# Will this change to a Trainium2 kernel pass its check?

The kernel runs 3 model parts in a row (lintf, moonenc, read2) on the 8 cores of one Trainium2 chip. It is written with Tile and Bass and kept as a source tree under src/, which a build step joins into one file. The check builds it, runs it in the instruction-level simulator with the race detector on, and compares the outputs with a reference. The source before the change passes.

## The change

~~~diff
--- a/src/common/arena.py
+++ b/src/common/arena.py
@@ -61,7 +61,8 @@
 }
 READ_W = {
     **rows(139776, ("r_wd1", [96, 8, 576], BF)),
-    **rows(196096, ("r_wd0", [96, 8, 576], BF), ("r_gu", [96, 6, 2, 192], BF)),
+    **rows(196096, ("r_wd0", [96, 8, 576], BF)),
+    **rows(133120, ("r_gu", [96, 6, 2, 192], BF)),
 }
 READ = {
     **rows(
--- a/src/lintf/front.py
+++ b/src/lintf/front.py
@@ -68,7 +68,7 @@
         attend.turn(e, 1)
         attend.mix(e, 2)
         attend.turn(e, 2)
-        warm.fill(e, 7, 20, last=True)
+        warm.fill(e, 7, 10, last=True)
 def run(e):
     with exchange.meet(e, [e.sb("mix_r")]) as cc:
         section(e)
--- a/src/moonenc/handover.py
+++ b/src/moonenc/handover.py
@@ -14,14 +14,14 @@
     with exchange.meet(e, [sb("m_hT_all")], stream="features") as cc:
         with e.tc.tile_critical(name="handover", done=done):
             fold.half(e, 0)
-            warm.claim(e, done, 3, 6)
+            warm.claim(e, done, 6)
             warm.fill(e, 6, 10)
             e.dve.wait_ge(s("f_y"), 1)
             norm.to_features(e, sb("y0")[:, 0:416], sb("m_hT")[:], sb("m_ga")[:, 0, :], 2, s("f_ln"), 0)
             fold.half(e, 1)
             evac.table(e, mybir.ActivationFunctionType.Exp).then_inc(s("f_spare"), 1)
-            table.claim(e, done, *units, banks=[4, 5, 6, 7])
-            table.flips(e, *units, banks=[4, 5, 6, 7])
-            warm.fill(e, 3, 6, last=True)
+            table.claim(e, done, *units, banks=[4, 5])
+            table.flips(e, *units, banks=[4, 5])
+            warm.fill(e, 6, 6, last=True)
         layer.gather_features(cc, e)
 
--- a/src/moonenc/layer.py
+++ b/src/moonenc/layer.py
@@ -51,7 +51,7 @@
             warm.fill(e, 2, 8, last=True)
         exchange.scatter(cc, sb("m_mix_r")[:], sb("m_mixT")[:], "R p (S t) -> S p R t", block=True)
     return n
-def block(e, layer, x, loads, n, mid, units, y0_all=None):
+def block(e, layer, x, loads, n, mid, units):
     s, sb, last = e.sem, e.sb, layer == C.LAYERS - 1
     out = sb("m_y") if last else sb("m_x")
     got = sb("y1_all") if last else sb("m_hT_all")
@@ -68,9 +68,7 @@
     done[(s("b_spare"), 1)] = [sb("spare")[:], sb("power")[:]]
     if not last:
         done[(s("b_ln"), chain)] += [sb("m_x")[:], sb("m_ga")[:], sb("m_hT")[:]]
-    with exchange.meet(e, [got] if y0_all is None else [got, y0_all], sems=2) as cc:
-        if y0_all is not None:
-            exchange.gather(cc, y0_all[:, :], sb("y0")[:], "R p c -> S (R p) c", slot=1)
+    with exchange.meet(e, [got]) as cc:
         with e.tc.tile_critical(name="moon_block", done=done):
             e.sp.wait_ge(s("b_o"), 1)
             n = stream.feed(e, done, loads, n)
--- a/src/read2/run.py
+++ b/src/read2/run.py
@@ -6,9 +6,12 @@
         gate.section(e)
         exchange.gather(cc, sb("r_hidT_all")[:], sb("r_hidT")[:], "R p m t -> S p R m t")
     down.run(e)
-def after(e):
+def after(e, y0_all, outs):
     sb = e.sb
-    with exchange.meet(e, [sb("r_o"), sb("r_mls")], sems=2) as cc:
+    with exchange.meet(e, [sb("r_o"), sb("r_mls"), y0_all], sems=3) as cc:
+        exchange.gather(cc, y0_all[:, :], sb("y0")[:], "R p c -> S (R p) c", slot=2)
+        e.sp.dma_start(outs[1][:, :].rearrange("(r p) f -> p r f", p=96), sb("y1_all")[:])
+        e.sp.dma_start(outs[0][:, :], y0_all[:, :])
         readout.section(e)
         exchange.gather(cc, sb("r_mls")[:], sb("r_ml")[:], "R p k -> S p R k", slot=1)
         exchange.gather(cc, sb("r_o")[:], sb("r_send")[:], "R p f -> S p R f")
--- a/src/schedule.py
+++ b/src/schedule.py
@@ -23,12 +23,10 @@
         handover.run(e, (5, 7))
         consts.moon(e)
         n = layer.attention(e, [*moonenc.out(ins, 0), *moonenc.down(ins, 0), *table[6:10]], n, (12, 2))
-        n = layer.block(e, 0, e.sb("y0"), [*moonenc.qkv(ins, 1), *read2.gains(ins)], n, (14, 3), (17, 8), y0_all)
-        n = layer.attention(e, [*moonenc.out(ins, 1), *moonenc.up(ins, 1), *moonenc.down(ins, 1), *table[10:12]], n, (25, 0))
+        n = layer.block(e, 0, e.sb("y0"), [*moonenc.qkv(ins, 1), *moonenc.out(ins, 1), *read2.gains(ins), *table[10:12]], n, (14, 3), (17, 8))
+        n = layer.attention(e, [*moonenc.up(ins, 1), *moonenc.down(ins, 1)], n, (25, 0))
         n = layer.block(e, 1, e.sb("m_x"), [*read2.gate(ins), *read2.down(ins)], n, (25, 3), (28, 2))
         read2_run.before(e)
-        nc.sync.dma_start(outs[0][:, :], y0_all[:, :])
-        nc.sync.dma_start(outs[1][:, :].rearrange("(r p) f -> p r f", p=96), e.sb("y1_all")[:])
-        read2_run.after(e)
+        read2_run.after(e, y0_all, outs)
         nc.sync.dma_start(outs[2][:, :], e.sb("r_out")[:])
 
~~~

## Review

The diff moves r_gu from the row at 196096 to offset 133120 in src/common/arena.py, among other edits. This look reads that file to learn which tiles share the bytes from 133120 on and how rows assigns offsets: who else lies at r_gu's new place?

~~~text
$ cat -n src/common/arena.py | sed -n '1,80p'
1	from concourse import mybir
2	BF, F32 = mybir.dt.bfloat16, mybir.dt.float32
3	SIZE = 212480
4	def rows(at, *specs):
5	    out = {}
6	    for name, shape, dtype in specs:
7	        n = 2 if dtype is BF else 4
8	        for d in shape[1:]:
9	            n *= d
10	        out[name] = (at, shape, dtype)
11	        at += n + 31 & ~31
12	    out["end"] = (at, None, None)
13	    return out
14	LINTF_FRONT = rows(
15	    55296,
16	    *((f"x{g}", [128, 2, 1024], BF) for g in range(3)),
17	    *((f"hn{i}", [128, 1024], BF) for i in range(6)),
18	    ("hT", [128, 8, 768], BF),
19	    ("wq", [128, 8, 128], BF), ("wk", [128, 8, 128], BF), ("wv", [128, 8, 128], BF),
20	    ("qz", [128, 2, 768], BF), ("kT", [128, 768], BF), ("vaug", [128, 6, 2, 65], BF),
21	    ("elu0", [128, 2, 256], F32), ("elu1", [128, 2, 256], F32),
22	    ("mixn", [128, 6, 128], BF), ("mixT", [128, 768], BF),
23	    ("in_st", [128, 6, 2, 6], F32), ("in_mv", [128, 6, 2], F32), ("den", [128, 4], F32),
24	)
25	LINTF_SCORES = rows(LINTF_FRONT["hn0"][0], *((f"sT{g}{h}", [128, 1408], BF) for g in range(2) for h in range(2)))
26	LINTF_MID = rows(
27	    116736,
28	    ("w_o", [128, 8, 1024], BF),
29	    ("w_mup", [128, 8, 512], BF), ("w_mdown", [128, 4, 1024], BF),
30	    ("h2T_a0", [128, 8, 8, 48], BF), ("h2T_a1", [128, 8, 8, 48], BF), ("hidT", [128, 4, 768], BF),
31	    ("yT0", [128, 8, 4, 96], BF), ("yT1", [128, 8, 4, 96], BF),
32	    ("yr0", [128, 8, 4, 96], BF), ("yr1", [128, 8, 4, 96], BF),
33	    ("mix_r", [128, 8, 96], BF),
34	    ("x_own", [96, 1024], BF), ("row", [96, 1024], BF), ("xb", [96, 1024], F32), ("res", [96, 1024], F32),
35	    ("h2n", [96, 1024], BF), ("h2T", [128, 2, 8, 48], BF),
36	)
37	LINTF_OUT = rows(LINTF_MID["h2n"][0], ("y0", [96, 1024], BF))
38	MOON_W = {
39	    **rows(116736, ("mw_up", [128, 4, 1664], BF), ("m_bdown", [96, 2, 416], BF), ("mw_qkv", [104, 4, 3, 52], BF)),
40	    **rows(133120, ("mw_o", [52, 8, 416], BF)),
41	    **rows(149504, ("mw_down", [128, 13, 416], BF)),
42	}
43	MOON = rows(
44	    161792,
45	    ("m_n", [96, 416], BF), ("m_hT", [104, 4, 96], BF), ("m_hT_all", [104, 4, 768], BF),
46	    ("m_qk", [128, 6, 2, 52], BF), ("m_rot", [128, 8, 3, 2, 16], F32),
47	    ("m_qkT", [128, 2, 768], BF), ("m_vaug", [128, 6, 53], BF), ("m_negm", [128, 6], BF), ("m_inv", [128, 6], F32), ("m_max", [128, 6, 2], F32),
48	    ("r_gm", [128, 576], BF), ("r_go", [128, 576], BF),
49	)
50	MOON_LATE = rows(
51	    180224,
52	    *((f"m_pT{k}", [128, 768], BF) for k in range(3)),
53	    ("m_mixn", [128, 6, 52], BF), ("m_mixT", [52, 768], BF), ("m_mix_r", [52, 8, 96], BF),
54	    ("m_hid", [128, 13, 96], BF), ("m_h2T", [128, 4, 96], BF),
55	)
56	MOON_X = rows(192512, ("m_x", [96, 416], F32), ("m_xb", [96, 416], F32))
57	MOON_OUT = rows(161792 + 832 + 768, ("y1_all", [96, 8, 416], BF), ("m_y", [96, 416], BF))
58	TABLE = {
59	    **rows(0, *((f"tab{k}", [128, 4, 576], BF) for k in range(12))),
60	    **rows(55296, *((f"tabT{k}", [128, 5, 512], BF) for k in range(12))),
61	}
62	READ_W = {
63	    **rows(139776, ("r_wd1", [96, 8, 576], BF)),
64	    **rows(196096, ("r_wd0", [96, 8, 576], BF), ("r_gu", [96, 6, 2, 192], BF)),
65	}
66	READ = {
67	    **rows(
68	        170880,
69	        ("r_x", [128, 576], BF), ("r_h", [128, 576], BF), ("r_hT6", [96, 6, 128], BF), ("r_a", [128, 192], F32),
70	        ("r_hid", [128, 192], BF), ("r_hidT", [96, 2, 128], BF), ("r_ss", [128, 2], F32),
71	    ),
72	    **rows(
73	        116736,
74	        *((f"r_p{k}", [128, 1024], BF) for k in range(2)), *((f"r_pT{k}", [128, 8, 128], BF) for k in range(2)),
75	        ("r_acc", [128, 576], F32), ("r_h2", [128, 576], BF), ("r_hT", [128, 5, 128], BF),
76	    ),
77	    **rows(149504, ("r_o", [128, 8, 576], BF), ("r_send", [128, 576], BF)),
78	    **rows(
79	        180224,
80	        ("r_hidT_all", [96, 8, 2, 128], BF), *((f"r_dg{k}", [128, 128], BF) for k in range(8)), ("r_out", [128, 576], BF),
~~~

Arena lines 26-37, 40 and 64 and the diff answer: r_gu at 133120 lies on mw_o (133120, 6656 bytes), while its old place from 205312 covered y0 at 206336. Hazards: r_gu over mw_o, early mw_o load, y0 and y1_all lifetime, exchange slots and waits, PSUM banks 3 and 6. The diff names exchange.meet with sems=3; where is it defined and what callers does it have?

~~~text
$ grep -rnE 'def (meet|gather|scatter|feed|claim|fill|flips|units|gains|out|qkv|gate)\b|exchange\.meet|warm\.(fill|claim)|y0_all|mw_o|r_gu|sb\("y0"\)' src
src/schedule.py:10:    y0_all = nc.dram_tensor("y0_all", [768, 1024], arena.BF)
src/schedule.py:26:        n = layer.block(e, 0, e.sb("y0"), [*moonenc.qkv(ins, 1), *read2.gains(ins)], n, (14, 3), (17, 8), y0_all)
src/schedule.py:30:        nc.sync.dma_start(outs[0][:, :], y0_all[:, :])
src/common/warm.py:1:def fill(e, bank, n, last=False):
src/common/warm.py:7:def claim(e, done, *banks):
src/common/arena.py:40:    **rows(133120, ("mw_o", [52, 8, 416], BF)),
src/common/arena.py:64:    **rows(196096, ("r_wd0", [96, 8, 576], BF), ("r_gu", [96, 6, 2, 192], BF)),
src/common/stream.py:2:def feed(e, done, loads, first, queue=None):
src/common/exchange.py:2:def meet(e, outs, sems=1, stream=None):
src/common/exchange.py:4:def gather(cc, out, src, pattern, slot=0):
src/common/exchange.py:7:def scatter(cc, out, src, pattern, slot=0, block=False):
src/moonenc/handover.py:11:        (s("f_y"), 2): [sb("y0")[:], sb("xb")[:], e.pairs[0][:]],
src/moonenc/handover.py:14:    with exchange.meet(e, [sb("m_hT_all")], stream="features") as cc:
src/moonenc/handover.py:17:            warm.claim(e, done, 3, 6)
src/moonenc/handover.py:18:            warm.fill(e, 6, 10)
src/moonenc/handover.py:20:            norm.to_features(e, sb("y0")[:, 0:416], sb("m_hT")[:], sb("m_ga")[:, 0, :], 2, s("f_ln"), 0)
src/moonenc/handover.py:25:            warm.fill(e, 3, 6, last=True)
src/moonenc/layer.py:23:    with exchange.meet(e, [sb("m_mix_r")]) as cc:
src/moonenc/layer.py:30:            warm.claim(e, done, 2)
src/moonenc/layer.py:45:            warm.fill(e, 2, 3)
src/moonenc/layer.py:51:            warm.fill(e, 2, 8, last=True)
src/moonenc/layer.py:54:def block(e, layer, x, loads, n, mid, units, y0_all=None):
src/moonenc/layer.py:60:        (s("b_o"), 1): [sb("m_mix_r")[:], sb("mw_o")[:]],
src/moonenc/layer.py:71:    with exchange.meet(e, [got] if y0_all is None else [got, y0_all], sems=2) as cc:
src/moonenc/layer.py:72:        if y0_all is not None:
src/moonenc/layer.py:73:            exchange.gather(cc, y0_all[:, :], sb("y0")[:], "R p c -> S (R p) c", slot=1)
src/moonenc/layer.py:82:            warm.claim(e, done, 2)
src/moonenc/layer.py:83:            warm.fill(e, 2, 4)
src/moonenc/layer.py:87:                warm.fill(e, 2, 10)
src/moonenc/layer.py:94:            warm.fill(e, 2, 34 if last else 12, last=True)
src/moonenc/mlp.py:7:    pipe.accumulate(e.pe, ps, [(e.sb("m_mix_r")[:, r, :], e.sb("mw_o")[:, r, :]) for r in range(8)]).then_inc(e.sem("b_o"), 1)
src/moonenc/plan.py:9:def qkv(ins, layer):
src/moonenc/plan.py:11:def out(ins, layer):
src/moonenc/plan.py:12:    return [("mw_o", ins["moonenc_w_o"][layer].rearrange("(r p) n -> p r n", p=52))]
src/read2/down.py:34:        warm.claim(e, done, 4)
src/read2/down.py:35:        warm.fill(e, 4, 14)
src/read2/down.py:38:        warm.fill(e, 4, 4, last=True)
src/read2/readout.py:54:def gather(e, g):
src/read2/readout.py:106:        warm.claim(e, done, 4)
src/read2/readout.py:107:        warm.fill(e, 4, 44, last=True)
(62 lines in all)
~~~

The search showed exchange.meet at src/common/exchange.py:2, and layer.py:60, where b_o at 1 frees m_mix_r and mw_o. The block call now carries the layer-1 mw_o load, while mlp.py:7 reads mw_o. This look reads src/moonenc/layer.py: where in block does the feed stand, and what does sp wait for before it?

~~~text
$ cat -n src/moonenc/layer.py | sed -n '1,80p'
1	from concourse import mybir
2	from src.common import evac, exchange, stream, warm
3	from src.moonenc import attend, config as C, mlp, norm, qkv
4	from src.read2 import table
5	ACTF = mybir.ActivationFunctionType
6	def attention(e, loads, n, units):
7	    s, sb, tiles = e.sem, e.sb, C.TILES
8	    done = {
9	        (s("a_qkv"), 2): [sb("m_hT_all")[:], sb("mw_qkv")[:]],
10	        (s("a_rot"), 4): [sb("m_rot")[:], sb("m_cos")[:], sb("m_sin")[:]],
11	        (s("a_qk_tp"), 2): [sb("m_qk")[:]],
12	        (s("a_qkT0"), 1): [], (s("a_qkT1"), 1): [], (s("a_s"), 2 * tiles): [],
13	        (s("a_max"), 3 * tiles): [e.pairs[0][:], sb("m_max")[:]],
14	        (s("a_sT"), tiles): [sb("m_qkT")[:], sb("m_negm")[:]],
15	        (s("a_p"), tiles): [e.pairs[1][:], e.pairs[2][:]],
16	        (s("a_mix"), tiles): [sb("m_vaug")[:], *(sb(f"m_pT{k}")[:] for k in range(3))],
17	        (s("a_mixn"), 4): [sb("m_inv")[:]],
18	        (s("a_mix_tp"), 2): [sb("m_mixn")[:]],
19	        (s("a_cp"), 2): [],
20	        (s("a_mixT0"), 1): [sb("m_mixT")[:], e.pairs[3][:]], (s("a_mixT1"), 1): [sb("m_mixT")[:], e.pairs[3][:]],
21	        (s("a_spare"), 1): [sb("spare")[:], sb("power")[:]],
22	    }
23	    with exchange.meet(e, [sb("m_mix_r")]) as cc:
24	        with e.tc.tile_critical(name="moon_attend", done=done):
25	            e.sp.wait_ge(s("a_qkv"), 2)
26	            n = stream.feed(e, done, loads, n)
27	            for b in (0, 1):
28	                qkv.project(e, b)
29	                qkv.rotate(e, b)
30	            warm.claim(e, done, 2)
31	            qkv.flip(e, 0)
32	            qkv.flip(e, 1)
33	            attend.rowmax(e, 0)
34	            for j in range(tiles):
35	                if j + 1 < tiles:
36	                    attend.rowmax(e, j + 1)
37	                attend.weights(e, j)
38	                if j == 5:
39	                    attend.divide(e, 0)
40	                if j > 0:
41	                    attend.mix(e, j - 1)
42	            attend.turn(e, 0)
43	            attend.mix(e, 5)
44	            attend.divide(e, 1)
45	            warm.fill(e, 2, 3)
46	            attend.turn(e, 1)
47	            evac.table(e, ACTF.Gelu_apprx_tanh).then_inc(s("a_spare"), 1)
48	            if units[1]:
49	                table.claim(e, done, *units, banks=[0, 1])
50	                table.flips(e, *units, banks=[0, 1])
51	            warm.fill(e, 2, 8, last=True)
52	        exchange.scatter(cc, sb("m_mix_r")[:], sb("m_mixT")[:], "R p (S t) -> S p R t", block=True)
53	    return n
54	def block(e, layer, x, loads, n, mid, units, y0_all=None):
55	    s, sb, last = e.sem, e.sb, layer == C.LAYERS - 1
56	    out = sb("m_y") if last else sb("m_x")
57	    got = sb("y1_all") if last else sb("m_hT_all")
58	    chain = 8 if last else 15
59	    done = {
60	        (s("b_o"), 1): [sb("m_mix_r")[:], sb("mw_o")[:]],
61	        (s("b_ln"), chain): [x[:], sb("m_st")[:], sb("m_mv")[:], sb("m_n")[:], sb("m_gm")[:], e.pairs[0][:]],
62	        (s("b_xb"), 1): [sb("m_bdown")[:]],
63	        (s("b_up"), 3): [sb("mw_up")[:], sb("m_h2T")[:]],
64	        (s("b_hid"), 3): [e.pairs[1][:], e.pairs[2][:]],
65	        (s("b_dn"), 1): [sb("m_hid")[:], sb("mw_down")[:]],
66	        (s("b_y"), 1): [sb("m_xb")[:], sb("m_x")[:], out[:], e.pairs[2][:]],
67	    }
68	    done[(s("b_spare"), 1)] = [sb("spare")[:], sb("power")[:]]
69	    if not last:
70	        done[(s("b_ln"), chain)] += [sb("m_x")[:], sb("m_ga")[:], sb("m_hT")[:]]
71	    with exchange.meet(e, [got] if y0_all is None else [got, y0_all], sems=2) as cc:
72	        if y0_all is not None:
73	            exchange.gather(cc, y0_all[:, :], sb("y0")[:], "R p c -> S (R p) c", slot=1)
74	        with e.tc.tile_critical(name="moon_block", done=done):
75	            e.sp.wait_ge(s("b_o"), 1)
76	            n = stream.feed(e, done, loads, n)
77	            mlp.project(e, x[:, 0:416])
78	            table.claim(e, done, *mid, banks=[6, 7], act_only=True)
79	            table.flips_on_act(e, mid[0], 0, mid[1], banks=[6, 7])
80	            norm.to_features(e, sb("m_x")[:], sb("m_h2T")[:104], sb("m_gm")[:, layer, :], 1, s("b_ln"), 1)
~~~

layer.py:75-76 show sp waiting for b_o at 1 before feed, and line 60 retires mw_o at that count; mlp.py:7 increments b_o. Next: stream.feed numbers loads from n, and the diff reorders them. This look prints src/common/stream.py: what does feed increment?

~~~text
$ grep -rnE '.*' src/common/stream.py
1:RING = 16
2:def feed(e, done, loads, first, queue=None):
3:    for k, (name, src, *view) in enumerate(loads, first):
4:        sem, dst = e.sem(f"ring{k % RING}"), e.sb(name)
5:        assert (sem, 16) not in done, f"{name}: more than {RING} loads in a section"
6:        done[(sem, 16)] = [dst[:]]
7:        (queue or e.sp).dma_start(view[0](dst) if view else dst[:], src).then_inc(sem, 16)
8:    return first + len(loads)
9:def section(e, loads, first, label, queue=None):
10:    done = {}
11:    with e.tc.tile_critical(name=label, done=done):
12:        return feed(e, done, loads, first, queue)
~~~

stream.feed and exchange.meet are both called around the lines that the diff edits, layer.py:71-76. This look reads src/common/exchange.py whole: how do meet and gather use outs, sems and slot?

~~~text
$ grep -rnE '.*' src/common/exchange.py
1:ALL = [list(range(8))]
2:def meet(e, outs, sems=1, stream=None):
3:    return e.tc.collective(replica_groups=ALL, shared_outs=[o[:] for o in outs], sems=sems, stream=stream)
4:def gather(cc, out, src, pattern, slot=0):
5:    n = cc.remote_dma_broadcast_einops(out, src, remote_sem=cc.sems[slot], repeat=pattern)
6:    cc.wait_inc(cc.sems[slot], n, acquire=[out])
7:def scatter(cc, out, src, pattern, slot=0, block=False):
8:    n = cc.remote_dma_broadcast_einops(out, src, remote_sem=cc.sems[slot], rearrange=pattern)
9:    cc.wait_inc(cc.sems[slot], n, acquire=[out], block_collective=block)
~~~

stream.py:5 limits a section to 16 loads and line 6 retires each tile at its own semaphore; exchange.py:2-6 declare each out as shared and wait on cc.sems[slot]. The handover hunk cuts table.claim and table.flips to banks 4 and 5. This look reads src/read2/table.py: how do both use the bank list, and what waits before a bank is rewritten?

~~~text
$ grep -rnE '.*' src/read2/table.py
1:from src.common import pipe
2:from src.common.arena import BF
3:UNITS = 30
4:def _unit(e, q, bank):
5:    g, u = divmod(q, 5)
6:    if u < 4:
7:        k, c = 2 * g + u // 2, 2 * (u % 2)
8:        ps = e.bank(bank, [128, 2, 512], BF)
9:        blocks = [(ps[:, n, 128 * b : 128 * b + 128], e.sb(f"tab{k}")[:, b, 128 * (c + n) : 128 * (c + n) + 128]) for n in (0, 1) for b in range(4)]
10:        return blocks, [(e.sb(f"tabT{k}")[:, c : c + 2, :], ps)]
11:    ps = e.bank(bank, [64, 2, 512], BF)
12:    blocks = [(ps[:, n, 128 * b : 128 * b + 128], e.sb(f"tab{2 * g + n}")[:, b, 512:576]) for n in (0, 1) for b in range(4)]
13:    return blocks, [(e.sb(f"tabT{2 * g + n}")[0:64, 4, :], ps[:, n, :]) for n in (0, 1)]
14:def claim(e, done, first, count, banks, act_only=False):
15:    s = e.sem
16:    pieces = sorted({2 * (q // 5) + n for q in range(first, first + count) for n in ((q % 5) // 2,) * (q % 5 < 4) + (0, 1) * (q % 5 == 4)})
17:    kept = [*(e.pairs[p][:] for p in sorted({k // 2 for k in banks})), *(e.sb(f"tabT{k}")[:] for k in pieces)]
18:    if act_only:
19:        done[(s("u_ps"), count)] = [e.sb("ident")[:], *(e.sb(f"tab{k}")[:] for k in pieces)]
20:        done[(s("u_ev"), count)] = kept
21:    else:
22:        done[(s("t_ps"), count)] = [e.sb("ident")[:], *(e.sb(f"tab{k}")[:] for k in pieces)]
23:        for b in (0, 1):
24:            done[(s(f"t_ev{b}"), (count + 1 - b) // 2)] = kept
25:def flips(e, first, count, banks):
26:    s, ring = e.sem, len(banks)
27:    for k in range(count):
28:        blocks, moves = _unit(e, first + k, banks[k % ring])
29:        if k >= ring:
30:            e.pe.wait_ge(s(f"t_ev{k % 2}"), (k - ring) // 2 + 1)
31:        pipe.transposes(e.pe, blocks, e.sb("ident")[:]).then_inc(s("t_ps"), 1)
32:        eng = e.act if k % 2 else e.dve
33:        eng.wait_ge(s("t_ps"), k + 1)
34:        for out, src in moves:
35:            last = eng.copy(out, src) if k % 2 else eng.tensor_copy(out, src)
36:        last.then_inc(s(f"t_ev{k % 2}"), 1)
37:def flips_on_act(e, first, start, count, banks):
38:    s, ring = e.sem, len(banks)
39:    for k in range(start, start + count):
40:        blocks, moves = _unit(e, first + k, banks[k % ring])
(47 lines in all)
~~~

table.py:29-30 with two banks make unit k wait for its bank's copy, so two banks keep count. y0 (206336 to 208384) and y1_all (163392 to 170048) must now live until read2's after. The rest of src/common/arena.py is next: which later tiles lie on those bytes, and how does the arena place them?

~~~text
$ cat -n src/common/arena.py | sed -n '78,157p'
78	    **rows(
79	        180224,
80	        ("r_hidT_all", [96, 8, 2, 128], BF), *((f"r_dg{k}", [128, 128], BF) for k in range(8)), ("r_out", [128, 576], BF),
81	        ("r_sq", [128, 576], F32), ("r_m", [128, 6], F32), ("r_nm", [128, 6], F32), ("r_al", [128, 6], F32), ("r_s", [128, 6], F32),
82	        ("r_l", [128, 6], F32), ("r_ml", [128, 2], F32), ("r_mls", [128, 8, 2], F32), ("r_w", [128, 8], F32), ("r_wl", [128, 8], F32), ("r_fin", [128, 4], F32),
83	        ("r_y", [128, 576], F32),
84	    ),
85	}
86	CONST = rows(
87	    LINTF_MID["end"][0],
88	    ("ident", [128, 128], BF), ("mask3", [128, 3, 128], BF),
89	    ("ga", [128, 8], BF), ("ba", [128, 8], BF), ("gm", [128, 8], BF), ("bm", [128, 8], BF),
90	    ("bq", [128, 1], BF), ("bk", [128, 1], BF), ("bup", [128, 4], BF), ("bv", [128, 128], BF),
91	    ("vec", [128, 20], F32), ("vec2", [128, 20], F32),
92	    ("m_cos", [128, 6, 16], BF), ("m_sin", [128, 6, 16], BF), ("m_ga", [104, 2, 4], BF), ("m_gm", [104, 2, 4], BF),
93	    ("m_st", [96, 1, 6], F32), ("m_mv", [96, 2], F32),
94	    ("power", [128, 1], F32), ("spare", [128, 1], F32), ("o_st", [96, 2, 6], F32), ("o_mv", [96, 2], F32),
95	)
96	PLAN = {}
97	for part in (LINTF_FRONT, LINTF_SCORES, LINTF_MID, LINTF_OUT, CONST, MOON_W, MOON, MOON_LATE, MOON_X, MOON_OUT, TABLE, READ_W, READ):
98	    PLAN.update({k: v for k, v in part.items() if k != "end"})
99	assert MOON_W["end"][0] <= 160320 and MOON["end"][0] <= 180224 and MOON_LATE["end"][0] <= 192512 and LINTF_FRONT["end"][0] <= 116736 and CONST["end"][0] <= SIZE, (LINTF_FRONT["end"], CONST["end"])
100	def psum(nc):
101	    return [nc.alloc_psum_tensor(f"pair{k}", [128, 2, 512], F32) for k in range(4)]
~~~

Arena lines 78-84 put the late read2 tiles at 180224 to 192480, line 44 leaves y0 clear, and lines 56, 64, 67 and 77 leave y0 and y1_all clear once r_gu is gone from 205312. Next hazard: the handover hunk moves warm.fill from bank 3 to 6. What do warm.claim and warm.fill retire?

~~~text
$ grep -rnE 'f_y"|fold|e\.bank\(bank|def bank|"warm|w_pe|done\[|bank // 2|def sem|tc\.sem|free_sem|def collective' src
src/common/warm.py:4:        product = e.pe.matmul(e.bank(bank, [128, 384]), e.sb("ident")[:], mask, start=True, stop=True)
src/common/warm.py:6:        product.then_inc(e.sem("warm"), 1)
src/common/warm.py:8:    done[(e.sem("warm"), 1)] = [e.sb("ident")[:], e.sb("mask3")[:], *(e.pairs[p][:] for p in sorted({k // 2 for k in banks}))]
src/common/stream.py:6:        done[(sem, 16)] = [dst[:]]
src/common/env.py:14:    def sem(self, name):
src/common/env.py:19:    def bank(self, k, shape, dtype=arena.F32):
src/moonenc/handover.py:3:from src.lintf import fold
src/moonenc/handover.py:11:        (s("f_y"), 2): [sb("y0")[:], sb("xb")[:], e.pairs[0][:]],
src/moonenc/handover.py:16:            fold.half(e, 0)
src/moonenc/handover.py:19:            e.dve.wait_ge(s("f_y"), 1)
src/moonenc/handover.py:21:            fold.half(e, 1)
src/moonenc/norm.py:13:    ps = e.bank(bank, [104, 4, 96], BF)
src/moonenc/layer.py:68:    done[(s("b_spare"), 1)] = [sb("spare")[:], sb("power")[:]]
src/moonenc/layer.py:70:        done[(s("b_ln"), chain)] += [sb("m_x")[:], sb("m_ga")[:], sb("m_hT")[:]]
src/read2/table.py:8:        ps = e.bank(bank, [128, 2, 512], BF)
src/read2/table.py:11:    ps = e.bank(bank, [64, 2, 512], BF)
src/read2/table.py:19:        done[(s("u_ps"), count)] = [e.sb("ident")[:], *(e.sb(f"tab{k}")[:] for k in pieces)]
src/read2/table.py:20:        done[(s("u_ev"), count)] = kept
src/read2/table.py:22:        done[(s("t_ps"), count)] = [e.sb("ident")[:], *(e.sb(f"tab{k}")[:] for k in pieces)]
src/read2/table.py:24:            done[(s(f"t_ev{b}"), (count + 1 - b) // 2)] = kept
src/lintf/norm_in.py:23:    halves = [e.bank(bank + b, [128, 4, 256], BF) for b in (0, 1)]
src/lintf/norm_in.py:41:        src, fn = e.bank(bank + b, [128, 4, 256], BF), evac.affine_v if on_dve else evac.affine_a
src/lintf/fold.py:11:    e.dve.tensor_tensor(e.sb("y0")[:, cols], ps, e.sb("xb")[:, cols], ALU.add).then_inc(e.sem("f_y"), 1)
~~~

Besides ident and mask3, warm.py:8 retires only the pairs of the banks given, so claim(6) covers pair 3 and drops pair 1. norm.py:13 takes e.bank(bank), and handover.py:20 passes 2, likely as that bank. This look reads src/moonenc/handover.py: does any entry of done name e.pairs[1], the pair of bank 2?

~~~text
$ cat -n src/moonenc/handover.py | sed -n '1,28p'
1	from concourse import mybir
2	from src.common import evac, exchange, warm
3	from src.lintf import fold
4	from src.moonenc import layer, norm
5	from src.read2 import table
6	def run(e, units):
7	    s, sb = e.sem, e.sb
8	    done = {
9	        (s("f_ln"), 7): [sb("m_st")[:], sb("m_mv")[:], sb("m_n")[:], sb("m_ga")[:], e.pairs[1][:], sb("m_hT")[:]],
10	        (s("f_ps"), 2): [sb("yr0")[:], sb("yr1")[:]],
11	        (s("f_y"), 2): [sb("y0")[:], sb("xb")[:], e.pairs[0][:]],
12	        (s("f_spare"), 1): [sb("spare")[:], sb("power")[:]],
13	    }
14	    with exchange.meet(e, [sb("m_hT_all")], stream="features") as cc:
15	        with e.tc.tile_critical(name="handover", done=done):
16	            fold.half(e, 0)
17	            warm.claim(e, done, 3, 6)
18	            warm.fill(e, 6, 10)
19	            e.dve.wait_ge(s("f_y"), 1)
20	            norm.to_features(e, sb("y0")[:, 0:416], sb("m_hT")[:], sb("m_ga")[:, 0, :], 2, s("f_ln"), 0)
21	            fold.half(e, 1)
22	            evac.table(e, mybir.ActivationFunctionType.Exp).then_inc(s("f_spare"), 1)
23	            table.claim(e, done, *units, banks=[4, 5, 6, 7])
24	            table.flips(e, *units, banks=[4, 5, 6, 7])
25	            warm.fill(e, 3, 6, last=True)
26	        layer.gather_features(cc, e)
~~~

handover.py:9 names e.pairs[1] at f_ln 7, so dropping pair 1 from warm is covered, and warm.fill on bank 6 stays under claim(6). Next hazard: read2/run.py reads y0_all inside the meet block after wait_inc. Which lines of lib/concourse define the collective, wait_inc, acquire and block_collective?

~~~text
$ grep -rnE 'def (collective|wait_inc|remote_dma_broadcast_einops)\b|block_collective|shared_outs|acquire=' lib/concourse
(library or docs, not printed)
~~~

The search listed users of collective and acquire, and pointed to lib/concourse/open_sends.py:656, where an error text names wait_inc with block_collective=True or a GpSimd wait in a critical section; it printed no definition in Tile. The after hunk adds a third gather without block, as exchange.py:4-6 shows. This look reads around that line: when is a collective with such sends refused?

~~~text
$ cat -n lib/concourse/open_sends.py | sed -n '596,672p'
(library or docs, not printed)
~~~

open_sends.py:653-656 is an error text on descriptor rings reset while a send that counts on its own local_sem may still read them, with some path that lacks a GpSimd wait for its count; exchange.py:5 passes remote_sem and no local_sem, so that text likely does not concern this gather. Open: the count of loads in block 0 against 16, other sp instructions in after, and readers of r_gu and y1_all. Which lines of src show these?

~~~text
$ grep -rnE 'y1_all|r_gu|e\.sp\.|outs\[|return \[|def gains|READ_W|"r_gm"|"r_go"' src
src/schedule.py:30:        nc.sync.dma_start(outs[0][:, :], y0_all[:, :])
src/schedule.py:31:        nc.sync.dma_start(outs[1][:, :].rearrange("(r p) f -> p r f", p=96), e.sb("y1_all")[:])
src/schedule.py:33:        nc.sync.dma_start(outs[2][:, :], e.sb("r_out")[:])
src/common/arena.py:48:    ("r_gm", [128, 576], BF), ("r_go", [128, 576], BF),
src/common/arena.py:57:MOON_OUT = rows(161792 + 832 + 768, ("y1_all", [96, 8, 416], BF), ("m_y", [96, 416], BF))
src/common/arena.py:62:READ_W = {
src/common/arena.py:64:    **rows(196096, ("r_wd0", [96, 8, 576], BF), ("r_gu", [96, 6, 2, 192], BF)),
src/common/arena.py:97:for part in (LINTF_FRONT, LINTF_SCORES, LINTF_MID, LINTF_OUT, CONST, MOON_W, MOON, MOON_LATE, MOON_X, MOON_OUT, TABLE, READ_W, READ):
src/common/arena.py:101:    return [nc.alloc_psum_tensor(f"pair{k}", [128, 2, 512], F32) for k in range(4)]
src/moonenc/layer.py:25:            e.sp.wait_ge(s("a_qkv"), 2)
src/moonenc/layer.py:57:    got = sb("y1_all") if last else sb("m_hT_all")
src/moonenc/layer.py:75:            e.sp.wait_ge(s("b_o"), 1)
src/moonenc/plan.py:5:    return [
src/moonenc/plan.py:10:    return [("mw_qkv", ins[f"moonenc_w_{n}"][layer].rearrange("(p c) e -> p c e", c=4), lambda t, k=k: t[:, :, k, :]) for k, n in enumerate("qkv")]
src/moonenc/plan.py:12:    return [("mw_o", ins["moonenc_w_o"][layer].rearrange("(r p) n -> p r n", p=52))]
src/moonenc/plan.py:14:    return [
src/moonenc/plan.py:19:    return [("mw_down", ins["moonenc_w_down"][layer].rearrange("(p m) n -> p m n", m=13))]
src/moonenc/plan.py:21:    return [("m_bdown", ins["moonenc_b_down"][:, :].unsqueeze(0).to_broadcast([96, 2, 416]))]
src/read2/down.py:28:        (s("d_n"), 4): [sb("r_y")[:], sb("r_sq")[:], sb("r_ss")[:], sb("r_go")[:], sb("power")[:]],
src/read2/down.py:32:        e.sp.wait_ge(s("d_t"), 2)
src/read2/down.py:36:        norm.rms(e, sb("r_y")[:], sb("r_h2")[:], sb("r_go")[:], 1, s("d_n"))
src/read2/gate.py:7:    y, x = e.sb("y1_all"), e.sb("r_x")
src/read2/gate.py:23:    w = e.sb("r_gu")[:].rearrange("p c n h -> p c (n h)")
src/read2/gate.py:39:        (s("g_in"), 2): [sb("y1_all")[:]],
src/read2/gate.py:40:        (s("g_n"), 4): [sb("r_x")[:], sb("r_sq")[:], sb("r_ss")[:], sb("r_gm")[:], sb("power")[:]],
src/read2/gate.py:42:        (s("g_h"), 6): [sb("r_hT6")[:], sb("r_gu")[:], sb("r_a")[:], sb("r_hid")[:], sb("r_hidT")[:], e.pairs[0][:], e.pairs[1][:]],
src/read2/gate.py:52:        norm.rms(e, sb("r_x")[:], sb("r_h")[:], sb("r_gm")[:], 0, s("g_n"))
src/read2/plan.py:5:    return [(f"tab{k}", rows[:, 4 * k : 4 * k + 4, :]) for k in range(12)]
src/read2/plan.py:7:    return [("r_gu", ins[f"read2_w_{n}"][:, :].rearrange("(p c) n -> p c n", p=96), lambda t, k=k: t[:, :, k, :]) for k, n in enumerate(("gate", "up"))]
src/read2/plan.py:8:def gains(ins):
src/read2/plan.py:9:    return [(f"r_{n.replace('_', '')[:2]}", ins[f"read2_{n}"][:].unsqueeze(0).to_broadcast([128, 576])) for n in ("g_m", "g_out")]
src/read2/plan.py:12:    return [("r_wd0", rows[:, 0:8, :]), ("r_wd1", rows[:, 8:16, :])]
src/build.py:152:        return [x.decode() for x in lines]
src/lintf/mlp.py:42:            e.sp.wait_ge(s("m_up"), 1)
src/lintf/project.py:56:            e.sp.wait_ge(s("o_go"), 1)
src/lintf/plan.py:18:    return [x[0], x[1], wq, x[2], wk, wv, *bias, ("bv", _bcast(ins["lintf_b_v"], 128))]
src/lintf/plan.py:20:    return [("ga", _vec(ins["lintf_g_a"])), ("ba", _vec(ins["lintf_b_a"]))]
src/lintf/plan.py:23:    return [
src/lintf/plan.py:29:    return [("row", _bcast(ins["lintf_b_mdown"], 96))]
~~~

The diff and the last grep show 3 qkv loads (moonenc/plan.py:10), 1 mw_o load, 2 gains and 2 table loads in block 0, so 8 against RING 16, and r_gu read in read2/gate.py. The grep did not show the inside of readout.section. The check is to settle one question: does the changed kernel pass?

## Verdict

1. The change delays the y0 gather to read2 after, moves r_gu, loads mw_o and the last tables earlier, and trims warm and handover banks.
2. y0 spans 206336 to 208384; the old r_gu started at 205312 and overlapped it. The new r_gu spans 133120 to 137728. Some later rows of arena.py end at 160320, 180000, 192480, 195840 and, for r_wd0, 205312. y1_all (163392 to 170048) is clear of r_o, r_send (to 159872) and r_x (170880).
3. r_gu lies on mw_o (133120 to 139776). In both blocks sp waits for b_o at 1 before feed (layer.py:75-76), which mlp.py:7 increments at the last product reading mw_o. This covers the early mw_o load and r_gu; mw_up, m_bdown and mw_qkv end at 132960, r_wd1 starts at 139776.
4. Block 0 has 3+1+2+2 = 8 loads, under RING 16 (stream.py:1-5).
5. With two banks, table.py:29-30 makes unit k wait for t_ev of k-2, the copy from its bank. handover.py:9 names pair 1 at f_ln 7, table.claim names pair 2, warm.claim(6) names pair 3.
6. The gather has its own slot 2 and an acquire on y0_all (exchange.py:5-6). Sends of y0 stand before the sp read of y0_all, so a cycle is unlikely; Tile's collective code and readout.section were not read, so this stays open, weighed as small.
The result is likely a pass.

Forecast: passes.

## The check

~~~text
tile_stack_lintf_moonenc_read2.py: 38 modules, 1339 lines
Relative error of output 0 in the simulator: 3.109e-03
Relative error of output 1 in the simulator: 3.564e-03
Relative error of output 2 in the simulator: 8.972e-03
1 passed
~~~

## What the pass rests on

The check passed, which answers the question on the changed kernel. The choice that its safety rests on most is likely r_gu at 133120, since the gather reads y0 after block 1 loads r_gu. src/common/env.py:14 printed def sem. How does e.sb turn an arena row into memory, and does an overlap matter there?

~~~text
$ cat -n src/common/env.py | sed -n '1,45p'
1	from src.common import arena, sems
2	class Env:
3	    def __init__(self, tc, ins, outs):
4	        self.tc, self.nc, self.ins, self.outs = tc, tc.nc, ins, outs
5	        nc = tc.nc
6	        self.pe, self.act, self.dve, self.pool, self.sp = nc.tensor, nc.scalar, nc.vector, nc.gpsimd, nc.sync
7	        self.base, self.placed, self.sems = nc.sbuf_base + 31 & ~31, {}, {}
8	        self.pairs = arena.psum(nc)
9	    def sb(self, name):
10	        if name not in self.placed:
11	            offset, shape, dtype = arena.PLAN[name]
12	            self.placed[name] = self.nc.alloc_sbuf_tensor_at(name, shape, dtype, offset=self.base + offset)
13	        return self.placed[name]
14	    def sem(self, name):
15	        name = sems.OF.get(name, name)
16	        if name not in self.sems:
17	            self.sems[name] = self.tc.alloc_semaphore(name)
18	        return self.sems[name]
19	    def bank(self, k, shape, dtype=arena.F32):
20	        pair = self.pairs[k // 2][:] if dtype is arena.F32 else self.pairs[k // 2][:].bitcast(dtype)
21	        n = 1
22	        for d in shape[1:]:
23	            n *= d
24	        flat = pair.rearrange("p b f -> p (b f)")
25	        start = (k % 2) * (flat.shape[1] // 2)
26	        ap = flat[: shape[0], start : start + n]
27	        if len(shape) == 2:
28	            return ap
29	        names = "abcd"[: len(shape) - 1]
30	        return ap.rearrange(f"p ({' '.join(names)}) -> p {' '.join(names)}", **dict(zip(names, shape[1:])))
~~~

env.py:9-12 answer: e.sb places each tile by alloc_sbuf_tensor_at at its arena offset, and no test of overlap stands in those lines. This patch puts r_gu back at 205312, where the source before the change had it, and leaves the late y0 gather. How does the check report y0 then?

r_gu at 133120 keeps the read2 gate weights off y0, which spans 206336 to 208384 and is now sent to y0_all in read2 after, behind the load of r_gu in block 1. At 205312 r_gu spans to 209920 (6*2*192*2 = 4608 bytes) and covers y0 on the same 96 partitions. The load comes first in the program, so the gather should read bytes last written through r_gu, and the check of reads should reject it.

~~~diff
--- a/src/common/arena.py
+++ b/src/common/arena.py
@@ -62,7 +62,7 @@
 READ_W = {
     **rows(139776, ("r_wd1", [96, 8, 576], BF)),
     **rows(196096, ("r_wd0", [96, 8, 576], BF)),
-    **rows(133120, ("r_gu", [96, 6, 2, 192], BF)),
+    **rows(205312, ("r_gu", [96, 6, 2, 192], BF)),
 }
 READ = {
     **rows(
~~~

The build should succeed and the simulator should stop with a bad read: the remote send of y0 in read2 after likely finds y0's bytes potentially conflicting with r_gu, with no output compared.

~~~text
tile_stack_lintf_moonenc_read2.py: 38 modules, 1339 lines
E   concourse.bass_interp.WorkerFailure: Worker process crashed during simulation: 4 (exit code 1), 5 (exit code 1), 7 (exit code 1)
E   Worker 4 raised RuntimeError: Attempt to read data for sbuf tensor timed_kernel/y0_1197 (id: 96) accessed memory that's potentially conflicting with
E     - timed_kernel/r_gu_2370 (debug: Some(OpDebugInfo(OpDebugInfoData { op_name: None, tensorizer_id: None, filename: Some("tile_stack_lintf_moonenc_read2.py"), lineno: Some(144), bass_funcname: Some("common_env__Env.sb"), kernel_name: Some("test_tile_stack_lintf_moonenc_read2:timed_kernel"), 
E    [len(self.mem_ids) = 167]
E   caused by RuntimeError: in instruction I-2760: OpDebugInfo(OpDebugInfoData { op_name: None, tensorizer_id: None, filename: Some("tile_stack_lintf_moonenc_read2.py"), lineno: Some(215), bass_funcname: Some("common_exchange__gather"), kernel_name: Some("test_tile_stack_lintf_moonenc_read2:timed_kernel"), 
E   (The other workers' errors are in this exception's `raised`, and on stderr.)
1 failed
~~~

## Why

In src/common/arena.py the change moves r_gu from 205312 to 133120, clear of y0 at 206336 to 208384, which src/read2/run.py now gathers in after, behind the r_gu load in block 1. The try that put r_gu back at 205312 bears this out: the gather's read of y0 was rejected as potentially conflicting with r_gu. At 133120 r_gu lies on mw_o; before the feed that loads it, sp waits for b_o at 1 (src/moonenc/layer.py:73), which the last product reading mw_o increments (src/moonenc/mlp.py:7). No run isolates that wait, the two handover banks or the third gather slot.

In this kernel r_gu over y0 held with the gather of y0 in block 0, ahead of the r_gu load; with the gather behind that load it failed, and r_gu off y0 held.

Read before the verdict: src/common/arena.py:1-80, src/moonenc/layer.py:1-80, src/common/arena.py:78-157, src/moonenc/handover.py:1-28, lib/concourse/open_sends.py:596-672.
